# Will this change to a Trainium2 kernel pass its check?

The kernel runs 3 model parts in a row (gemma1b, dsv2, olmo1) on the 8 cores of one Trainium2 chip. It is written with Tile and Bass and kept as a source tree under src/, which a build step joins into one file. The check builds it, runs it in the instruction-level simulator with the race detector on, and compares the outputs with a reference. The source before the change passes.

## The change

~~~diff
--- a/src/common/exchange.py
+++ b/src/common/exchange.py
@@ -1,11 +1,43 @@
+from concourse import mybir
+from concourse.libnrt import get_dma_mask_from_physical, logical_to_physical_core_id, PhysicalAddress
 CHIP = [list(range(8))]
-def _swap(tc, every, mine, **how):
-    with tc.collective(replica_groups=CHIP, shared_outs=[every], sems=1) as cc:
+class Round:
+    def __init__(self, tc, into):
+        self.tc, self.into = tc, into
+    def __enter__(self):
+        self.ctx = self.tc.collective(replica_groups=CHIP, shared_outs=self.into, sems=len(self.into))
+        self.cc = self.ctx.__enter__()
+        return self
+    def __exit__(self, *exc):
+        return self.ctx.__exit__(*exc)
+    def _send(self, i, mine, **how):
+        count = self.cc.remote_dma_broadcast_einops(self.into[i], mine, remote_sem=self.cc.sems[i], **how)
+        self.cc.wait_inc(self.cc.sems[i], count, acquire=[self.into[i]])
+    def gather(self, i, mine, pattern="R p n t -> S p R n t"):
+        self._send(i, mine, repeat=pattern)
+    def scatter(self, i, mine, pattern="R p S n t -> S p R n t"):
+        self._send(i, mine, rearrange=pattern)
+def _route(arm, rank):
+    phys = logical_to_physical_core_id(arm.logical - arm.logical % 8 + rank, arm.node_id_4)
+    to = PhysicalAddress.from_phys(phys, node_id=arm.node_id_4)
+    return to.pnc, to.rid, get_dma_mask_from_physical(int(arm) % 128, phys)
+def to_rank0(tc, every, mine):
+    nc = tc.nc
+    nc.sync.dma_start(every[0], mine)
+    with tc.collective(replica_groups=CHIP, shared_outs=[every[:]], sems=1, stream="rows") as cc:
         (arrived,) = cc.sems
-        count = cc.remote_dma_broadcast_einops(every, mine, remote_sem=arrived, **how)
-        cc.wait_inc(arrived, count, acquire=[every])
-def gather(tc, every, mine, pattern="R p n t -> S p R n t"):
-    _swap(tc, every, mine, repeat=pattern)
-def scatter(tc, parts, mine, pattern="R p S n t -> S p R n t"):
-    _swap(tc, parts, mine, rearrange=pattern)
+        for arm in tc.SwitchCoreId(engines=[mybir.EngineType.Pool], n=128):
+            rank = arm.logical % 8
+            if rank:
+                pid, rid, mask = _route(arm, 0)
+                cc.remote_dma(every[rank], mine, remote_sem=arrived, pid=pid, routing_id=rid, dma_engine_mask=mask)
+            else:
+                cc.wait_entry_barrier(synchronizes=[every[:]])
+                phys = [logical_to_physical_core_id(arm.logical + r, arm.node_id_4) for r in range(8)]
+                total = sum(get_dma_mask_from_physical(p, phys[0]).bit_count() for p in phys[1:])
+                cc.wait_inc(arrived, total, acquire=[every[:]])
+def on_rank0(tc, body):
+    for arm in tc.SwitchCoreId(engines=[mybir.EngineType.SP], n=128):
+        if arm.logical % 8 == 0:
+            body()
 
--- a/src/common/setup.py
+++ b/src/common/setup.py
@@ -32,6 +32,7 @@
         nc.sync.dma_start(t.own[:48, i, :], mine.rearrange("o j d -> (o j) d"))
     nc.sync.dma_start(c.pos[:, 2:4], t.where[:, bass.ds(pid * 2 + 2, 2)])
 def load_rest(nc, ins, c, t):
+    nc.gpsimd.iota(t.key1[:], [[1, 8], [8, 48]], base=0, channel_multiplier=0)
     nc.gpsimd.dma_start(t.turns[:], t.tables[:, 128:384])
     nc.gpsimd.dma_start(c.pos[:, 0:2], t.where[:, 0:2])
     for name, (first, rows, _, _) in GAINS.items():
@@ -51,10 +52,9 @@
             dve.up(nc.vector.tensor_scalar(c.gain[:, at : at + count], got[:, at - first : at - first + count], added, factor, ALU.add, ALU.mult))
 def fill_first(nc, lanes, arena, c, t):
     b = arena.banks
-    uses = [c.eps, c.ident, c.ones, c.ident32, c.gain, c.mask1, c.pos, c.cos1, c.sin1, t.grow, t.key1, t.late, t.own, b[0], b[2]]
+    uses = [c.eps, c.ident, c.ones, c.ident32, c.gain, c.cos1, c.sin1, t.grow, t.own, b[0], b[2]]
     with lanes.section("setup", uses) as s:
-        pe, act, dve, pool = s.pe, s.act, s.dve, s.pool
-        keys = pool.up(nc.gpsimd.iota(t.key1[:], [[1, 8], [8, 48]], base=0, channel_multiplier=0))
+        pe, act, dve = s.pe, s.act, s.dve
         nc.vector.memset(c.ones[:], 1.0)
         for i, value in enumerate(EPS):
             nc.vector.memset(c.eps[:, i : i + 1], value)
@@ -69,7 +69,9 @@
         act.up(nc.scalar.copy(c.sin1[:], half(b[2])[:, 64:112]))
         nc.vector.wait_ge(pe.sem, rows)
         gains(nc, dve, c, half(b[0]), 0, LATER)
-        nc.vector.wait_ge(pool.sem, keys)
+def mask(nc, lanes, c, t):
+    with lanes.section("setup.mask", [c.mask1, c.pos, t.key1, t.late]) as s:
+        dve = s.dve
         key = t.key1[:].rearrange("p c j -> p (c j)")
         late = dve.up(nc.vector.tensor_scalar(t.late[:], key, c.pos[:, 2:3], None, ALU.is_gt))
         nc.vector.wait_ge(dve.sem, late)
--- a/src/common/stream.py
+++ b/src/common/stream.py
@@ -3,14 +3,16 @@
     def __init__(self, tc):
         self.tc, self.turn = tc, 0
         self.sems = [tc.alloc_semaphore(f"stream{i}") for i in range(self.DEPTH)]
-    def load(self, tensor, source, dst=None):
+    def batch(self, *loads):
         sem = self.sems[self.turn % self.DEPTH]
-        with self.tc.tile_critical(name=f"load{self.turn}", done={(sem, 16): [tensor[:]]}):
-            self.tc.nc.sync.dma_start(tensor[:] if dst is None else dst, source).then_inc(sem, 16)
+        tensors = list({id(load[0]): load[0] for load in loads}.values())
+        with self.tc.tile_critical(name=f"load{self.turn}", done={(sem, 16 * len(loads)): [t[:] for t in tensors]}):
+            for tensor, source, *dst in loads:
+                self.tc.nc.sync.dma_start(dst[0] if dst else tensor[:], source).then_inc(sem, 16)
         self.turn += 1
-    def run(self, loads):
-        for load in loads:
-            self.load(*load)
+    def run(self, batches):
+        for loads in batches:
+            self.batch(*loads)
 def columns(tensor, source, count, dst=None):
     dst = tensor[:] if dst is None else dst
     step = source.shape[2] // count
--- a/src/dsv2/layer.py
+++ b/src/dsv2/layer.py
@@ -2,7 +2,7 @@
 def rows(env, name):
     return env.ins["dsv2_" + name].rearrange("(k p) n -> p k n", p=128)
 def attention_loads(env, m):
-    return [*columns(m.wkv, rows(env, "w_kv"), 2), (m.wq, rows(env, "w_q")), *columns(m.lift, rows(env, "w_lift"), 2), *columns(m.wo, rows(env, "w_o"), 4)]
+    return [columns(m.wkv, rows(env, "w_kv"), 2), [(m.wq, rows(env, "w_q"))], columns(m.lift, rows(env, "w_lift"), 2), columns(m.wo, rows(env, "w_o"), 4)]
 def pack(env, m):
     nc = env.nc
     with env.lanes.section("dsv2.pack", [m.wq, m.wkv, m.wqr, m.wkr]) as s:
@@ -14,9 +14,9 @@
     both = m.gu[:, : 16 * 1368].rearrange("p (k n) -> p k n", k=16)
     gate = columns(m.gu, rows(env, "w_gate"), 2, both[:, :, 0:684])
     up = columns(m.gu, rows(env, "w_up"), 2, both[:, :, 684:1368])
-    return [gate[0], up[0], gate[1], up[1]]
+    return [[*gate, *up]]
 def lower_loads(env, m):
     down = env.ins["dsv2_w_down"]
     body = down[:640, :].rearrange("(k p) n -> p k n", p=128)
-    return [*columns(m.down, body, 4, m.down[:, :5, :]), (m.down, down[640:, :], m.down[:44, 5, :])]
+    return [[*columns(m.down, body, 4, m.down[:, :5, :]), (m.down, down[640:, :], m.down[:44, 5, :])]]
 
--- a/src/dsv2/output.py
+++ b/src/dsv2/output.py
@@ -1,13 +1,12 @@
 from src.common import leave
 from src.common.arena import BF16
-from src.common.exchange import gather
+from src.common.exchange import to_rank0
 from src.dsv2.config import OWN, TILES, WIDTH
 def run(env, m, out):
     tc, nc, lanes, c, b = env.tc, env.nc, env.lanes, env.c, env.banks
     with lanes.section("dsv2.rows", [m.y1t, c.ident, m.nat, b[4], b[5]]) as s:
         leave.rows(nc, s, b[4:6], c.ident, lambda k: m.y1t[:, k, :], OWN, TILES, m.nat)
     every = nc.dram_tensor("y1_all", [8, OWN, WIDTH], BF16)
-    gather(tc, every[:, :, :], m.nat[:OWN, :], "R p f -> S R p f")
-    nc.sync.dma_start(out.rearrange("(j c) d -> c j d", c=8), every[:, :, :])
-    return every
+    to_rank0(tc, every, m.nat[:OWN, :])
+    return every, lambda: nc.sync.dma_start(out.rearrange("(j c) d -> c j d", c=8), every[:, :, :])
 
--- a/src/dsv2/plan.py
+++ b/src/dsv2/plan.py
@@ -6,9 +6,9 @@
     "wo": (W + 128128, [128, 2, 2048], BF16),
     "gu": (W, [128, 21984], BF16),
     "down": (W + 43968, [128, 6, 2048], BF16),
-    "wqr": (W + 140928, [128, 16, 128], BF16),
-    "wkr": (W + 145024, [128, 16, 128], BF16),
-    "hall": (A + 3328, [128, 8, 16, 32], BF16),
+    "wqr": (W + 144512, [128, 16, 128], BF16),
+    "wkr": (A + 25152, [128, 16, 128], BF16),
+    "hall": (W + 136320, [128, 8, 16, 32], BF16),
     "xg": (A + 13280, [128, 16, 32], F32),
     "sq": (A + 15328, [128, 16, 32], BF16),
     "lv": (A + 13280, [128, 4, 256], BF16),
@@ -25,11 +25,11 @@
     "kr": (A + 35040, [128, 2, 256], BF16),
     "v": (A + 36064, [128, 2, 256], BF16),
     "t": (A + 47008, [128, 2, 256], F32),
-    "sm": (A + 49792, [128, 4, 256], F32),
+    "sm": (W + 144512, [128, 4, 256], F32),
     "st": (A + 53888, [128, 16], F32),
-    "p": (A + 3328, [128, 4, 256], F32),
-    "pn": (A + 7424, [128, 4, 256], BF16),
-    "pt": (A + 9472, [128, 2, 2, 256], BF16),
+    "p": (W + 136320, [128, 4, 256], F32),
+    "pn": (W + 140416, [128, 4, 256], BF16),
+    "pt": (W + 142464, [128, 2, 2, 256], BF16),
     "part": (A + 37088, [128, 8, 16, 32], BF16),
     "sums": (A + 22848, [128, 8, 16, 32], BF16),
     "x1": (A + 32480, [128, 16, 32], F32),
--- a/src/gemma1b/layer.py
+++ b/src/gemma1b/layer.py
@@ -4,14 +4,14 @@
     return env.ins["gemma1b_" + name].rearrange("(k p) n -> p k n", p=128)
 def attention_loads(env, m):
     wq = rows(env, "w_q")
-    return [(m.wk, rows(env, "w_k")), (m.wv, rows(env, "w_v")), (m.wq0, wq[:, :, 0:512]), (m.wq1, wq[:, :, 512:1024]), (m.wo, rows(env, "w_o"))]
+    singles = [(m.wk, rows(env, "w_k")), (m.wv, rows(env, "w_v")), (m.wq0, wq[:, :, 0:512]), (m.wq1, wq[:, :, 512:1024]), (m.wo, rows(env, "w_o"))]
+    return [[load] for load in singles]
 def lift_loads(env, m):
-    gate, up = columns(m.gate, rows(env, "w_gate"), 3), columns(m.up, rows(env, "w_up"), 3)
-    return [load for pair in zip(gate, up) for load in pair]
+    return [columns(m.gate, rows(env, "w_gate"), 3), columns(m.up, rows(env, "w_up"), 3)]
 def lower_loads(env, m):
     down = env.ins["gemma1b_w_down"]
     full = len(HIDDEN_TILES) - 1
     tail = HIDDEN_TILES[-1][1]
     body = down[: 128 * full, :].rearrange("(k p) n -> p k n", p=128)
-    return [*columns(m.down, body, 4, m.down[:, :full, :]), (m.down, down[128 * full :, :], m.down[:tail, full, :])]
+    return [[*columns(m.down, body, 4, m.down[:, :full, :]), (m.down, down[128 * full :, :], m.down[:tail, full, :])]]
 
--- a/src/gemma1b/output.py
+++ b/src/gemma1b/output.py
@@ -1,12 +1,12 @@
 from src.common import leave
 from src.common.arena import BF16
-from src.common.exchange import gather
+from src.common.exchange import to_rank0
 from src.gemma1b.config import OWN, TILES, WIDTH
 def run(env, m, out):
     tc, nc, lanes, c, b = env.tc, env.nc, env.lanes, env.c, env.banks
     with lanes.section("gemma.rows", [c.y0t, c.ident, m.nat, b[4], b[5]]) as s:
         leave.rows(nc, s, b[4:6], c.ident, lambda k: c.y0t[:, k, :], OWN, TILES, m.nat)
     every = nc.dram_tensor("y0_all", [8, OWN, WIDTH], BF16)
-    gather(tc, every[:, :, :], m.nat[:OWN, :], "R p f -> S R p f")
-    nc.sync.dma_start(out.rearrange("(j c) d -> c j d", c=8), every[:, :, :])
+    to_rank0(tc, every, m.nat[:OWN, :])
+    return lambda: nc.sync.dma_start(out.rearrange("(j c) d -> c j d", c=8), every[:, :, :])
 
--- a/src/gemma1b/plan.py
+++ b/src/gemma1b/plan.py
@@ -41,7 +41,7 @@
     "parta": (A + 6912, [128, 8, 9, 32], BF16),
     "partb": (A + 41504, [128, 8, 9, 16], BF16),
     "sumsa": (A + 20544, [128, 8, 9, 32], BF16),
-    "sumsb": (A + 20544, [128, 8, 9, 16], BF16),
+    "sumsb": (A + 49792, [128, 8, 9, 16], BF16),
     "fold": (A + 11520, [128, 9, 32], F32),
     "fsq": (A + 12672, [128, 9, 32], BF16),
     "nat": (A + 47008, [128, 1152], BF16),
--- a/src/olmo1/layer.py
+++ b/src/olmo1/layer.py
@@ -1,10 +1,10 @@
 def loads(env, m):
     rows = lambda name: env.ins["olmo1_" + name].rearrange("(k p) n -> p k n", p=128)
     cache = lambda name: env.ins["olmo1_" + name].rearrange("b h s e -> s (b h) e")
-    return [
+    return [[load] for load in (
         (m.k, cache("k_past")),
         (m.wq, rows("w_q")), (m.wk, rows("w_k")), (m.wv, rows("w_v")),
         (m.v, cache("v_past")),
         (m.wo, rows("w_o")),
-    ]
+    )]
 
--- a/src/olmo1/output.py
+++ b/src/olmo1/output.py
@@ -1,5 +1,5 @@
 from src.common.consts import ALU
-from src.common.exchange import gather
+from src.common.exchange import Round
 from src.olmo1.config import SEQS
 def project(env, m):
     nc, lanes, c, b = env.nc, env.lanes, env.c, env.banks
@@ -10,11 +10,15 @@
         full = s.pe.up(last)
         nc.vector.wait_ge(s.pe.sem, full)
         s.dve.up(nc.vector.tensor_copy(m.y[:SEQS, :], b[6][:SEQS, :256]))
-def finish(env, m, y1, out):
+def clear(env, m):
+    env.nc.gpsimd.memset(m.x[:SEQS, :], 0.0)
+def residual(env, m, y1):
+    for r in range(8):
+        env.nc.sync.dma_start(m.x[6 * r : 6 * r + 6, :], y1[r, 0:6, :])
+def finish(env, m, out):
     tc, nc, lanes = env.tc, env.nc, env.lanes
-    for r in range(8):
-        nc.sync.dma_start(m.x[6 * r : 6 * r + 6, :], y1[r, 0:6, :])
-    gather(tc, m.yall[:SEQS, :, :], m.y[:SEQS, :], "R p f -> S p R f")
+    with Round(tc, [m.yall[:SEQS, :, :]]) as r:
+        r.gather(0, m.y[:SEQS, :], "R p f -> S p R f")
     with lanes.section("olmo.finish", [m.x, m.yall, m.out]) as s:
         s.dve.up(nc.vector.tensor_tensor(m.out[:SEQS, :], m.x[:SEQS, :], m.yall[:SEQS, :, :].rearrange("p c f -> p (c f)"), ALU.add))
     rows = out.rearrange("(j c) d -> c j d", c=8)
--- a/src/schedule.py
+++ b/src/schedule.py
@@ -32,7 +32,7 @@
 from src.common import setup
 from src.common.consts import GELU, LOG_EXP, SILU
 from src.common.env import Env
-from src.common.exchange import gather, scatter
+from src.common.exchange import Round, on_rank0
 def run(tc, ins, outs, stack):
     nc = tc.nc
     env = Env(tc, ins, stack)
@@ -42,27 +42,25 @@
     t = setup.place(nc, env.arena)
     with tc.manual_schedule():
         gemma_attention(env, g, t)
-        gather(tc, g.hall[:], g.h2[:])
-        setup.fill_rest(nc, env.lanes, env.arena, env.c, t)
         env.stream.run(g_layer.lower_loads(env, g))
         env.stream.run(d_layer.attention_loads(env, d))
         g_ffn.first(env, g)
         d_ffn.prepare(env, d)
         env.stream.run(d_layer.lift_loads(env, d))
-        scatter(tc, g.sumsa[:], g.parta[:])
-        g_ffn.lift_piece(env, g, 0, 4)
         dsv2_attention(env, d, g)
-        scatter(tc, d.sums[:], d.part[:])
-        env.stream.run(o_layer.loads(env, o))
-        o_cache.run(env, o)
-        d_attn_out.run(env, d)
-        gather(tc, d.hall2[:], d.h[:])
-        g_fold.run(env, g, second=True)
-        g_output.run(env, g, outs[0])
+        with Round(tc, [d.sums[:], d.hall2[:]]) as r:
+            r.scatter(0, d.part[:])
+            env.stream.run(o_layer.loads(env, o))
+            g_fold.run(env, g, second=True)
+            d_attn_out.run(env, d)
+            r.gather(1, d.h[:])
+            o_cache.run(env, o)
+        store0 = g_output.run(env, g, outs[0])
         d_ffn.first(env, d)
-        scatter(tc, d.sumsa[:], d.parta[:])
-        y1 = tail(env, d, o, outs)
-        o_output.finish(env, o, y1, outs[2])
+        y1, store1 = tail(env, d, o, outs)
+        o_output.clear(env, o)
+        on_rank0(tc, lambda: (store0(), o_output.residual(env, o, y1), store1()))
+        o_output.finish(env, o, outs[2])
 def gemma_attention(env, g, t):
     nc, tc = env.nc, env.tc
     setup.load_first(nc, env.ins, env.c, t)
@@ -75,51 +73,61 @@
     nc.scalar.preload_act_table_set(LOG_EXP)
     setup.fill_first(nc, env.lanes, env.arena, env.c, t)
     g_entry.run(env, g)
-    g_keys.run(env, g)
-    gather(tc, g.kvall[:], g.kvo[:])
-    g_queries.run(env, g)
-    g_scores.run(env, g)
-    g_mix.run(env, g)
-    g_attn_out.run(env, g)
+    with Round(tc, [g.kvall[:], g.hall[:]]) as r:
+        g_keys.run(env, g)
+        r.gather(0, g.kvo[:])
+        g_queries.run(env, g)
+        setup.mask(nc, env.lanes, env.c, t)
+        g_scores.run(env, g)
+        g_mix.run(env, g)
+        g_attn_out.run(env, g)
+        r.gather(1, g.h2[:])
+        setup.fill_rest(nc, env.lanes, env.arena, env.c, t)
 def dsv2_attention(env, d, g):
     nc, tc = env.nc, env.tc
-    nc.scalar.preload_act_table_set(LOG_EXP)
-    d_layer.pack(env, d)
-    g_fold.run(env, g, second=False)
-    d_entry.run(env, d)
-    gather(tc, d.hall[:], d.h[:])
-    d_latent.run(env, d)
-    gather(tc, d.latall[:], d.lat[:])
-    nc.scalar.preload_act_table_set(GELU)
-    g_ffn.lift_piece(env, g, 4, 7)
-    nc.scalar.preload_act_table_set(LOG_EXP)
-    g_ffn.lower_piece(env, g, 0, 9)
-    scatter(tc, g.sumsb[:], g.partb[:])
-    d_queries.run(env, d)
-    d_ffn.prepare_lower(env, d)
-    env.stream.run(d_layer.lower_loads(env, d))
-    d_keys.run(env, d)
+    with Round(tc, [g.sumsa[:], d.hall[:], d.latall[:], g.sumsb[:]]) as r:
+        r.scatter(0, g.parta[:])
+        d_layer.pack(env, d)
+        nc.scalar.preload_act_table_set(GELU)
+        g_ffn.lift_piece(env, g, 0, 4)
+        nc.scalar.preload_act_table_set(LOG_EXP)
+        g_fold.run(env, g, second=False)
+        d_entry.run(env, d)
+        r.gather(1, d.h[:])
+        d_latent.run(env, d)
+        r.gather(2, d.lat[:])
+        nc.scalar.preload_act_table_set(GELU)
+        g_ffn.lift_piece(env, g, 4, 7)
+        nc.scalar.preload_act_table_set(LOG_EXP)
+        g_ffn.lower_piece(env, g, 0, 9)
+        r.scatter(3, g.partb[:])
+        d_queries.run(env, d)
+        d_ffn.prepare_lower(env, d)
+        env.stream.run(d_layer.lower_loads(env, d))
+        d_keys.run(env, d)
     d_scores.run(env, d)
     d_mix.run(env, d)
 def tail(env, d, o, outs):
     nc, tc = env.nc, env.tc
-    nc.scalar.preload_act_table_set(SILU)
-    d_ffn.lift_piece(env, d, 0, 2)
-    nc.scalar.preload_act_table_set(LOG_EXP)
-    d_fold.run(env, d, second=False)
-    o_entry.run(env, o, d.y1t)
-    gather(tc, o.hall[:], o.h[:])
-    nc.scalar.preload_act_table_set(SILU)
-    d_ffn.lift_piece(env, d, 2, 6)
-    nc.scalar.preload_act_table_set(LOG_EXP)
-    o_token.run(env, o)
-    d_ffn.lower_piece(env, d, 0, 4)
-    o_scores.run(env, o)
-    o_mix.run(env, o)
-    gather(tc, o.mixall[:], o.mix[:])
-    d_ffn.lower_piece(env, d, 4, 16)
-    scatter(tc, d.sumsb[:], d.partb[:])
-    o_output.project(env, o)
-    d_fold.run(env, d, second=True)
+    with Round(tc, [d.sumsa[:], o.hall[:], o.mixall[:], d.sumsb[:]]) as r:
+        r.scatter(0, d.parta[:])
+        nc.scalar.preload_act_table_set(SILU)
+        d_ffn.lift_piece(env, d, 0, 2)
+        nc.scalar.preload_act_table_set(LOG_EXP)
+        d_fold.run(env, d, second=False)
+        o_entry.run(env, o, d.y1t)
+        r.gather(1, o.h[:])
+        nc.scalar.preload_act_table_set(SILU)
+        d_ffn.lift_piece(env, d, 2, 6)
+        nc.scalar.preload_act_table_set(LOG_EXP)
+        o_token.run(env, o)
+        d_ffn.lower_piece(env, d, 0, 4)
+        o_scores.run(env, o)
+        o_mix.run(env, o)
+        r.gather(2, o.mix[:])
+        d_ffn.lower_piece(env, d, 4, 16)
+        r.scatter(3, d.partb[:])
+        o_output.project(env, o)
+        d_fold.run(env, d, second=True)
     return d_output.run(env, d, outs[1])
 
~~~

## Review

The change merges several collectives into shared Round contexts, routes two final gathers to rank 0, moves tiles in two plans and batches loads. The question here is how src/schedule.py orders the phases, so that the lifetimes of the moved tiles can be listed.

~~~text
$ cat -n src/schedule.py | sed -n '1,70p'
1	import src.dsv2.attn_out as d_attn_out
2	import src.dsv2.entry as d_entry
3	import src.dsv2.ffn as d_ffn
4	import src.dsv2.fold as d_fold
5	import src.dsv2.keys as d_keys
6	import src.dsv2.latent as d_latent
7	import src.dsv2.layer as d_layer
8	import src.dsv2.mix as d_mix
9	import src.dsv2.output as d_output
10	import src.dsv2.plan as d_plan
11	import src.dsv2.queries as d_queries
12	import src.dsv2.scores as d_scores
13	import src.gemma1b.attn_out as g_attn_out
14	import src.gemma1b.entry as g_entry
15	import src.gemma1b.ffn as g_ffn
16	import src.gemma1b.fold as g_fold
17	import src.gemma1b.keys as g_keys
18	import src.gemma1b.layer as g_layer
19	import src.gemma1b.mix as g_mix
20	import src.gemma1b.output as g_output
21	import src.gemma1b.plan as g_plan
22	import src.gemma1b.queries as g_queries
23	import src.gemma1b.scores as g_scores
24	import src.olmo1.cache as o_cache
25	import src.olmo1.entry as o_entry
26	import src.olmo1.layer as o_layer
27	import src.olmo1.mix as o_mix
28	import src.olmo1.output as o_output
29	import src.olmo1.plan as o_plan
30	import src.olmo1.scores as o_scores
31	import src.olmo1.token as o_token
32	from src.common import setup
33	from src.common.consts import GELU, LOG_EXP, SILU
34	from src.common.env import Env
35	from src.common.exchange import gather, scatter
36	def run(tc, ins, outs, stack):
37	    nc = tc.nc
38	    env = Env(tc, ins, stack)
39	    g = env.arena.lay("gemma", g_plan.TABLE)
40	    d = env.arena.lay("dsv2", d_plan.TABLE)
41	    o = env.arena.lay("olmo", o_plan.TABLE)
42	    t = setup.place(nc, env.arena)
43	    with tc.manual_schedule():
44	        gemma_attention(env, g, t)
45	        gather(tc, g.hall[:], g.h2[:])
46	        setup.fill_rest(nc, env.lanes, env.arena, env.c, t)
47	        env.stream.run(g_layer.lower_loads(env, g))
48	        env.stream.run(d_layer.attention_loads(env, d))
49	        g_ffn.first(env, g)
50	        d_ffn.prepare(env, d)
51	        env.stream.run(d_layer.lift_loads(env, d))
52	        scatter(tc, g.sumsa[:], g.parta[:])
53	        g_ffn.lift_piece(env, g, 0, 4)
54	        dsv2_attention(env, d, g)
55	        scatter(tc, d.sums[:], d.part[:])
56	        env.stream.run(o_layer.loads(env, o))
57	        o_cache.run(env, o)
58	        d_attn_out.run(env, d)
59	        gather(tc, d.hall2[:], d.h[:])
60	        g_fold.run(env, g, second=True)
61	        g_output.run(env, g, outs[0])
62	        d_ffn.first(env, d)
63	        scatter(tc, d.sumsa[:], d.parta[:])
64	        y1 = tail(env, d, o, outs)
65	        o_output.finish(env, o, y1, outs[2])
66	def gemma_attention(env, g, t):
67	    nc, tc = env.nc, env.tc
68	    setup.load_first(nc, env.ins, env.c, t)
69	    setup.load_rest(nc, env.ins, env.c, t)
70	    pid = nc.sync.partition_id()
~~~

The order is printed: in the old source g_fold second runs after o_cache and d_attn_out, and the change puts it before both, inside a Round whose scatter is followed by the olmo loads. Open hazards are the new bytes of d.hall, d.wqr, d.wkr, d.sm, d.p, d.pn, d.pt and g.sumsb, and the entry rendezvous that each merged collective may share. Which bytes do the dsv2 tiles hold?

~~~text
$ cat -n src/dsv2/plan.py | sed -n '1,70p'
1	from src.common.arena import BF16, F32, WEIGHT as W, WORK as A
2	TABLE = {
3	    "wkv": (W + 93312, [128, 16, 576], BF16),
4	    "wq": (W + 111744, [128, 16, 384], BF16),
5	    "lift": (W + 124032, [128, 4, 512], BF16),
6	    "wo": (W + 128128, [128, 2, 2048], BF16),
7	    "gu": (W, [128, 21984], BF16),
8	    "down": (W + 43968, [128, 6, 2048], BF16),
9	    "wqr": (W + 140928, [128, 16, 128], BF16),
10	    "wkr": (W + 145024, [128, 16, 128], BF16),
11	    "hall": (A + 3328, [128, 8, 16, 32], BF16),
12	    "xg": (A + 13280, [128, 16, 32], F32),
13	    "sq": (A + 15328, [128, 16, 32], BF16),
14	    "lv": (A + 13280, [128, 4, 256], BF16),
15	    "h": (A + 16352, [128, 16, 32], BF16),
16	    "rs": (A + 17376, [128, 32], F32),
17	    "lat": (A + 17504, [128, 5, 32], BF16),
18	    "latg": (A + 17824, [128, 4, 32], F32),
19	    "lsq": (A + 18336, [128, 4, 32], BF16),
20	    "lrs": (A + 18592, [128, 32], F32),
21	    "mix": (A + 18720, [128, 2, 256], BF16),
22	    "latall": (A + 29920, [128, 8, 5, 32], BF16),
23	    "q": (A + 32480, [128, 3, 256], BF16),
24	    "kn": (A + 34016, [128, 2, 256], BF16),
25	    "kr": (A + 35040, [128, 2, 256], BF16),
26	    "v": (A + 36064, [128, 2, 256], BF16),
27	    "t": (A + 47008, [128, 2, 256], F32),
28	    "sm": (A + 49792, [128, 4, 256], F32),
29	    "st": (A + 53888, [128, 16], F32),
30	    "p": (A + 3328, [128, 4, 256], F32),
31	    "pn": (A + 7424, [128, 4, 256], BF16),
32	    "pt": (A + 9472, [128, 2, 2, 256], BF16),
33	    "part": (A + 37088, [128, 8, 16, 32], BF16),
34	    "sums": (A + 22848, [128, 8, 16, 32], BF16),
35	    "x1": (A + 32480, [128, 16, 32], F32),
36	    "hall2": (A + 3328, [128, 8, 16, 32], BF16),
37	    "act": (A + 34560, [128, 3, 208], F32),
38	    "hida": (A + 19744, [128, 6, 48], BF16),
39	    "hidb": (A + 20736, [128, 6, 208], BF16),
40	    "parta": (A + 23232, [128, 8, 16, 6], BF16),
41	    "sumsa": (A + 24768, [128, 8, 16, 6], BF16),
42	    "partb": (A + 37920, [128, 8, 16, 26], BF16),
43	    "sumsb": (A + 44576, [128, 8, 16, 26], BF16),
44	    "y1t": (A + 51232, [128, 16, 32], BF16),
45	    "nat": (A + 26304, [128, 2048], BF16),
46	}
~~~

The dsv2 table gives bytes per partition: new d.hall covers W+136320 to 144512, new d.wqr and d.sm start at W+144512, and new d.wkr covers A+25152 to 29248, inside d.sums, A+22848 to 31040. Which gemma tiles overlap these, and what lies at new g.sumsb, A+49792 to 52096?

~~~text
$ cat -n src/gemma1b/plan.py | sed -n '1,70p'
1	from src.common.arena import BF16, F32, WEIGHT as W, WORK as A
2	TABLE = {
3	    "wk": (W, [128, 9, 256], BF16),
4	    "wv": (W + 4608, [128, 9, 256], BF16),
5	    "wq0": (W + 9216, [128, 9, 512], BF16),
6	    "wq1": (W + 18432, [128, 9, 512], BF16),
7	    "wo": (W + 27648, [128, 8, 1152], BF16),
8	    "gate": (W + 46080, [128, 9, 864], BF16),
9	    "up": (W + 61632, [128, 9, 864], BF16),
10	    "down": (W + 77184, [128, 7, 1152], BF16),
11	    "xo": (A, [128, 1152], BF16),
12	    "xt": (A + 2304, [128, 9, 48], F32),
13	    "sq": (A + 4032, [128, 9, 48], BF16),
14	    "xg": (A + 4896, [128, 9, 48], F32),
15	    "rs": (A + 49600, [128, 48], F32),
16	    "ho": (A + 6624, [128, 9, 48], BF16),
17	    "kprod": (A + 7488, [128, 4, 48], F32),
18	    "ksq": (A + 8256, [128, 2, 48], BF16),
19	    "krs": (A + 8448, [128, 48], F32),
20	    "kvo": (A + 8640, [128, 4, 48], BF16),
21	    "kvall": (A + 9024, [128, 8, 4, 48], BF16),
22	    "vt": (A + 12096, [128, 2, 384], BF16),
23	    "v": (A + 13632, [128, 3, 256], BF16),
24	    "qprod": (A + 15168, [128, 4, 192], F32),
25	    "qsq": (A + 18240, [128, 2, 192], BF16),
26	    "qrs": (A + 19008, [128, 192], F32),
27	    "qt": (A + 19776, [128, 2, 192], BF16),
28	    "sm": (A + 20544, [128, 2, 384], F32),
29	    "p": (A + 23616, [128, 2, 384], F32),
30	    "pn": (A + 26688, [128, 2, 384], BF16),
31	    "pt": (A + 28224, [128, 3, 192], BF16),
32	    "st": (A + 29376, [128, 16], F32),
33	    "mix": (A + 29440, [128, 8, 48], BF16),
34	    "t": (A + 30208, [128, 9, 48], F32),
35	    "h2": (A + 31936, [128, 9, 48], BF16),
36	    "x1": (A + 45280, [128, 9, 48], F32),
37	    "hall": (A + 32800, [128, 8, 9, 48], BF16),
38	    "act": (A, [128, 3, 256], F32),
39	    "hida": (A + 3072, [128, 7, 256], BF16),
40	    "hidb": (A + 39712, [128, 7, 128], BF16),
41	    "parta": (A + 6912, [128, 8, 9, 32], BF16),
42	    "partb": (A + 41504, [128, 8, 9, 16], BF16),
43	    "sumsa": (A + 20544, [128, 8, 9, 32], BF16),
44	    "sumsb": (A + 20544, [128, 8, 9, 16], BF16),
45	    "fold": (A + 11520, [128, 9, 32], F32),
46	    "fsq": (A + 12672, [128, 9, 32], BF16),
47	    "nat": (A + 47008, [128, 1152], BF16),
48	}
~~~

The gemma table answers it: g.sumsb moves to A+49792 to 52096, past g.nat, which ends at 49312, and g.hall covers A+32800 to 39712. Open: setup.mask now runs between the two sends of one Round, so it matters whether its temporaries meet g.hall or gemma tiles still in use. Where do the setup and olmo sources place tiles?

~~~text
$ grep -rnE '^    "[a-z0-9]+": \((A|W|WORK|WEIGHT|SETUP)[^,]*, \[128, ?(8, (2|6|8|256|32|48|384|1|16|12)|256|2048|16|4|6|384|48|32|64|12).*|place\(|arena\.(put|at|take|lay)|^(WORK|WEIGHT|W|A|KEEP)\b' src
src/olmo1/plan.py:5:    "wq": (W + 117696, [128, 16, 256], BF16),
src/olmo1/plan.py:6:    "wk": (W + 125888, [128, 16, 256], BF16),
src/olmo1/plan.py:7:    "wv": (W + 134080, [128, 16, 256], BF16),
src/olmo1/plan.py:8:    "wo": (W + 142272, [128, 16, 256], BF16),
src/olmo1/plan.py:9:    "mean": (A + 11520, [128, 6], F32),
src/olmo1/plan.py:10:    "cen": (A + 11552, [128, 16, 6], F32),
src/olmo1/plan.py:11:    "cg": (A + 11936, [128, 16, 6], F32),
src/olmo1/plan.py:12:    "sq": (A + 12320, [128, 16, 6], BF16),
src/olmo1/plan.py:14:    "h": (A + 12544, [128, 16, 6], BF16),
src/olmo1/plan.py:15:    "hall": (A + 13280, [128, 8, 16, 6], BF16),
src/olmo1/plan.py:22:    "st": (A + 17504, [128, 16], F32),
src/olmo1/plan.py:23:    "p": (A + 17568, [128, 128], F32),
src/olmo1/plan.py:24:    "pn": (A + 18080, [128, 128], BF16),
src/olmo1/plan.py:26:    "new": (A + 18528, [128, 128], F32),
src/olmo1/plan.py:29:    "mixall": (A + 52256, [128, 8, 2, 48], BF16),
src/olmo1/plan.py:30:    "y": (A + 11520, [128, 256], BF16),
src/olmo1/plan.py:31:    "x": (A + 30400, [128, 2048], BF16),
src/olmo1/plan.py:32:    "yall": (A + 3328, [128, 8, 256], BF16),
src/olmo1/plan.py:33:    "out": (A + 7424, [128, 2048], BF16),
src/gemma1b/plan.py:7:    "wo": (W + 27648, [128, 8, 1152], BF16),
src/gemma1b/plan.py:15:    "rs": (A + 49600, [128, 48], F32),
src/gemma1b/plan.py:17:    "kprod": (A + 7488, [128, 4, 48], F32),
src/gemma1b/plan.py:19:    "krs": (A + 8448, [128, 48], F32),
src/gemma1b/plan.py:20:    "kvo": (A + 8640, [128, 4, 48], BF16),
src/gemma1b/plan.py:24:    "qprod": (A + 15168, [128, 4, 192], F32),
src/gemma1b/plan.py:32:    "st": (A + 29376, [128, 16], F32),
src/gemma1b/plan.py:33:    "mix": (A + 29440, [128, 8, 48], BF16),
src/schedule.py:39:    g = env.arena.lay("gemma", g_plan.TABLE)
src/schedule.py:40:    d = env.arena.lay("dsv2", d_plan.TABLE)
src/schedule.py:41:    o = env.arena.lay("olmo", o_plan.TABLE)
src/schedule.py:42:    t = setup.place(nc, env.arena)
src/common/setup.py:9:    "grow": (AT, [128, 128], BF16),
src/common/setup.py:10:    "key1": (AT + 256, [128, 8, 48], I32),
src/common/setup.py:11:    "late": (AT + 1792, [128, 384], F32),
src/common/setup.py:13:    "turns": (AT + 3840, [128, 256], F32),
src/common/setup.py:14:    "grow2": (AT + 4864, [128, 128], BF16),
src/common/setup.py:15:    "key2": (AT + 5120, [128, 8, 32], I32),
src/common/setup.py:19:def place(nc, arena):
src/common/setup.py:20:    t = arena.lay("setup", TEMPS)
src/common/env.py:11:        self.c = self.arena.lay("const", consts.TABLE)
(77 lines in all)
~~~

The grep shows o.hall at A+13280, o.mixall at A+52256, o.wv and o.wo over the new d.p, d.pn, d.pt and d.sm bytes, and setup temporaries from AT. It did not show the value of AT. Where does AT lie?

~~~text
$ cat -n src/common/setup.py | sed -n '1,80p'
1	import numpy as np
2	from concourse import bass, mybir
3	from src.common.arena import BF16, F32, WEIGHT, half
4	from src.common.consts import ALU, EPS, FAR, GAINS, LATER, ROWS
5	from src.common import tables
6	I32 = mybir.dt.int32
7	AT = WEIGHT + 136320
8	TEMPS = {
9	    "grow": (AT, [128, 128], BF16),
10	    "key1": (AT + 256, [128, 8, 48], I32),
11	    "late": (AT + 1792, [128, 384], F32),
12	    "own": (AT + 3328, [128, 2, 128], BF16),
13	    "turns": (AT + 3840, [128, 256], F32),
14	    "grow2": (AT + 4864, [128, 128], BF16),
15	    "key2": (AT + 5120, [128, 8, 32], I32),
16	    "cs2": (AT + 6144, [128, 2, 2, 32], BF16),
17	    "cs2r": (AT + 6400, [128, 2, 2, 4, 32], BF16),
18	}
19	def place(nc, arena):
20	    t = arena.lay("setup", TEMPS)
21	    t.tables = nc.inline_tensor(np.concatenate([tables.identity(), tables.quarter_turn(32), tables.quarter_turn(64)], axis=1), "tables32")
22	    t.where = nc.inline_tensor(tables.positions(), "positions32")
23	    return t
24	def load_first(nc, ins, c, t):
25	    nc.scalar.dma_start(c.ident32[:], t.tables[:, 0:128])
26	    for name, (first, rows, _, _) in GAINS.items():
27	        if first < LATER:
28	            nc.scalar.dma_start(t.grow[first : first + rows, :], ins[name].rearrange("(r d) -> r d", d=128))
29	def load_own(nc, ins, c, t, pid):
30	    for i, name in enumerate(("cos", "sin")):
31	        mine = ins["gemma1b_" + name].rearrange("(j c) d -> c j d", c=8)[bass.ds(pid, 1), :, :]
32	        nc.sync.dma_start(t.own[:48, i, :], mine.rearrange("o j d -> (o j) d"))
33	    nc.sync.dma_start(c.pos[:, 2:4], t.where[:, bass.ds(pid * 2 + 2, 2)])
34	def load_rest(nc, ins, c, t):
35	    nc.gpsimd.dma_start(t.turns[:], t.tables[:, 128:384])
36	    nc.gpsimd.dma_start(c.pos[:, 0:2], t.where[:, 0:2])
37	    for name, (first, rows, _, _) in GAINS.items():
38	        if first >= LATER:
39	            at = first - LATER
40	            nc.gpsimd.dma_start(t.grow2[at : at + rows, :], ins[name].rearrange("(r d) -> r d", d=128))
41	    for row, name in ((92, "olmo1_cos"), (93, "olmo1_sin")):
42	        for at in (0, 64):
43	            nc.gpsimd.dma_start(t.grow2[row - LATER : row - LATER + 1, at : at + 64], ins[name][:, :])
44	    for i, name in enumerate(("cos", "sin")):
45	        tiles = ins["dsv2_" + name].rearrange("(j q c) d -> c j q d", q=2, c=4)
46	        for k in range(4):
47	            nc.gpsimd.dma_start(t.cs2[32 * k : 32 * k + 32, i, :, :], tiles[k, :, :, :])
48	def gains(nc, dve, c, got, first, last):
49	    for at, count, added, factor in [*GAINS.values(), (92, 2, 0.0, 1.0)]:
50	        if first <= at < last:
51	            dve.up(nc.vector.tensor_scalar(c.gain[:, at : at + count], got[:, at - first : at - first + count], added, factor, ALU.add, ALU.mult))
52	def fill_first(nc, lanes, arena, c, t):
53	    b = arena.banks
54	    uses = [c.eps, c.ident, c.ones, c.ident32, c.gain, c.mask1, c.pos, c.cos1, c.sin1, t.grow, t.key1, t.late, t.own, b[0], b[2]]
55	    with lanes.section("setup", uses) as s:
56	        pe, act, dve, pool = s.pe, s.act, s.dve, s.pool
57	        keys = pool.up(nc.gpsimd.iota(t.key1[:], [[1, 8], [8, 48]], base=0, channel_multiplier=0))
58	        nc.vector.memset(c.ones[:], 1.0)
59	        for i, value in enumerate(EPS):
60	            nc.vector.memset(c.eps[:, i : i + 1], value)
61	        ident = dve.up(nc.vector.tensor_copy(c.ident[:], c.ident32[:]))
62	        nc.tensor.wait_ge(dve.sem, ident)
63	        rows = pe.up(nc.tensor.transpose(half(b[0])[:, 0:LATER], t.grow[:LATER, :], c.ident[:LATER, :LATER]))
64	        for i in range(2):
65	            last = nc.tensor.transpose(half(b[2])[:, 64 * i : 64 * i + 48], t.own[:48, i, :], c.ident[:48, :48])
66	        own = pe.up(last)
67	        nc.scalar.wait_ge(pe.sem, own)
68	        nc.scalar.copy(c.cos1[:], half(b[2])[:, 0:48])
69	        act.up(nc.scalar.copy(c.sin1[:], half(b[2])[:, 64:112]))
70	        nc.vector.wait_ge(pe.sem, rows)
71	        gains(nc, dve, c, half(b[0]), 0, LATER)
72	        nc.vector.wait_ge(pool.sem, keys)
73	        key = t.key1[:].rearrange("p c j -> p (c j)")
74	        late = dve.up(nc.vector.tensor_scalar(t.late[:], key, c.pos[:, 2:3], None, ALU.is_gt))
75	        nc.vector.wait_ge(dve.sem, late)
76	        out = dve.up(nc.vector.scalar_tensor_tensor(t.late[:], key, c.pos[:, 3:4], t.late[:], ALU.is_le, ALU.add))
77	        nc.vector.wait_ge(dve.sem, out)
78	        dve.up(nc.vector.tensor_scalar(c.mask1[:], t.late[:], FAR, None, ALU.mult))
79	def fill_rest(nc, lanes, arena, c, t):
80	    b = arena.banks
~~~

AT is W+136320 and cs2r, 1024 bytes long, ends at W+143744, inside new d.hall; setup.mask's t.key1 and t.late lie in W, away from g.hall, A+32800 to 39712. What decides now is when a collective's entry barrier frees shared_outs, and what remote_dma and stream do. Where does the library define them?

~~~text
$ grep -rnE 'def (collective|wait_entry_barrier|remote_dma|remote_dma_broadcast_einops|wait_inc|SwitchCoreId|_entry_barrier|_exit)\b|entry_barrier|shared_outs' lib/concourse
(library or docs, not printed)
~~~

The grep points to lib/concourse/tile.py, with the collective fields at 692, wait_inc at 727, the entry wait near 938 and remote_dma at 1108. What does wait_inc at 727 do on the block's own slots?

~~~text
$ cat -n lib/concourse/tile.py | sed -n '690,769p'
(library or docs, not printed)
~~~

The lines answer it: a wait_inc on one of the block's own slots, without block_collective, executes nothing itself. The change gives to_rank0 a separate stream, while both calls take the same name. What does tile.py say of streams, tokens and the ready signal?

~~~text
$ grep -rnE 'def collective|stream: |stream=|``stream``|ready signal|alternate_barrier_sems=|on some path|every path|def wait_entry_barrier|another stream' lib/concourse/tile.py
(library or docs, not printed)
~~~

The grep points to tile.py lines 605 to 624, on the ready signal, the token and streams. What accesses must be finished before the ready signal, and which semaphore does a send get?

~~~text
$ cat -n lib/concourse/tile.py | sed -n '592,671p'
(library or docs, not printed)
~~~

Lines 605 to 637 answer in part: a send without local_sem gets one of Tile's DMA-complete semaphores. Which local accesses precede the ready signal stays open. Open: bytes used inside a Round before arrival, by o_cache too, now after hall2's send. Where do the remaining olmo tiles lie?

~~~text
$ cat -n src/olmo1/plan.py | sed -n '1,36p'
1	from src.common.arena import BF16, F32, WEIGHT as W, WORK as A
2	TABLE = {
3	    "k": (W + 68544, [128, 96, 128], BF16),
4	    "v": (W + 93120, [128, 96, 128], BF16),
5	    "wq": (W + 117696, [128, 16, 256], BF16),
6	    "wk": (W + 125888, [128, 16, 256], BF16),
7	    "wv": (W + 134080, [128, 16, 256], BF16),
8	    "wo": (W + 142272, [128, 16, 256], BF16),
9	    "mean": (A + 11520, [128, 6], F32),
10	    "cen": (A + 11552, [128, 16, 6], F32),
11	    "cg": (A + 11936, [128, 16, 6], F32),
12	    "sq": (A + 12320, [128, 16, 6], BF16),
13	    "rs": (A + 12512, [128, 8], F32),
14	    "h": (A + 12544, [128, 16, 6], BF16),
15	    "hall": (A + 13280, [128, 8, 16, 6], BF16),
16	    "qk": (A + 14816, [128, 192], BF16),
17	    "turned": (A + 15200, [128, 192], F32),
18	    "qr": (A + 15968, [128, 192], BF16),
19	    "vt": (A + 16352, [128, 96], F32),
20	    "prod": (A + 16736, [128, 96], F32),
21	    "s": (A + 17120, [128, 96], F32),
22	    "st": (A + 17504, [128, 16], F32),
23	    "p": (A + 17568, [128, 128], F32),
24	    "pn": (A + 18080, [128, 128], BF16),
25	    "pt": (A + 18336, [128, 96], BF16),
26	    "new": (A + 18528, [128, 128], F32),
27	    "t": (A + 19040, [128, 96], F32),
28	    "mix": (A + 19424, [128, 2, 48], BF16),
29	    "mixall": (A + 52256, [128, 8, 2, 48], BF16),
30	    "y": (A + 11520, [128, 256], BF16),
31	    "x": (A + 30400, [128, 2048], BF16),
32	    "yall": (A + 3328, [128, 8, 256], BF16),
33	    "out": (A + 7424, [128, 2048], BF16),
34	}
~~~

The olmo plan answers it: o.k and o.v lie in W+68544 to 117696, and no olmo tile in A reaches d.hall2's 3328 to 11520 except o.yall and o.out. Open: tiles written between a Round's opening and an arrival. Which tiles does each section declare, and which are cleared?

~~~text
$ grep -rnE 'lanes\.section\((f?"(dsv2|olmo|gemma\.(ffn|fold|lift|lower|first|up|down))|name|[a-z])|uses = |nc\.(gpsimd|vector|any)\.memset\(m\.|DEPTH =|^(WEIGHT|WORK)|WORK =' src
src/olmo1/mix.py:5:    with lanes.section("olmo.mix", [m.v, m.pt, m.vt, m.t, m.mix, b[4], b[5]]) as s:
src/olmo1/output.py:6:    with lanes.section("olmo.project", [m.mixall, m.wo, m.y, b[6]]) as s:
src/olmo1/output.py:18:    with lanes.section("olmo.finish", [m.x, m.yall, m.out]) as s:
src/olmo1/cache.py:5:    with lanes.section("olmo.cache", [m.k, c.ident, *b]) as s:
src/olmo1/scores.py:7:    uses = [m.k, m.qr, m.s, m.st, m.p, m.pn, m.pt, m.new, c.ident, c.ident32, b[0], b[1], b[2], b[3], b[4]]
src/olmo1/scores.py:8:    with lanes.section("olmo.scores", uses) as s:
src/olmo1/token.py:5:    uses = [m.hall, m.wq, m.wk, m.wv, m.qk, m.turned, m.qr, m.vt, m.prod, c.turn64, c.gain, c.ones32, *b[:4]]
src/olmo1/token.py:6:    with lanes.section("olmo.token", uses) as s:
src/olmo1/entry.py:6:    uses = [x, m.mean, m.cen, m.cg, m.sq, m.rs, m.h, c.ones, c.gain, c.eps, b[6], b[7]]
src/olmo1/entry.py:7:    with lanes.section("olmo.entry", uses) as s:
src/gemma1b/mix.py:4:    uses = [m.v, m.pt, m.mix, m.wo, b[4], b[5], b[6]]
src/gemma1b/queries.py:6:    uses = [m.ho, m.wq0, m.wq1, m.qprod, m.qsq, m.qrs, m.qt, c.ones, c.gain, c.eps, c.cos1, c.sin1, b[5], b[6], b[7]]
src/gemma1b/fold.py:9:    uses = [sums, m.fold, m.fsq, m.rs, m.x1, c.y0t, c.ident, c.ones, c.gain, c.eps, b[7], b[6]]
src/gemma1b/fold.py:10:    with lanes.section("gemma.fold", uses) as s:
src/gemma1b/ffn.py:24:    with lanes.section("gemma.ffn", [m.hall, m.gate, m.up, m.down, m.act, m.hida, m.parta, *b[:7]]) as s:
src/gemma1b/ffn.py:30:    with lanes.section("gemma.lift", [m.hall, m.gate, m.up, m.act, m.hidb, *b[: min(3, last - first)]]) as s:
src/gemma1b/ffn.py:34:    with lanes.section("gemma.lower", [m.hidb, m.down, m.partb, *b[3 : 3 + min(3, last - first)]]) as s:
src/gemma1b/scores.py:7:    uses = [m.qt, m.kvall, m.vt, m.v, m.sm, m.p, m.pn, m.pt, m.st, c.mask1, c.ident, *b[:5]]
src/gemma1b/attn_out.py:6:    uses = [m.sq, m.xg, m.rs, m.t, m.xt, m.x1, m.h2, c.ones, c.gain, c.eps, b[6], b[7], b[5]]
src/gemma1b/keys.py:6:    uses = [m.ho, m.wk, m.wv, m.kprod, m.ksq, m.krs, m.kvo, c.ones, c.gain, c.eps, c.cos1, c.sin1, *b[:4]]
src/common/stream.py:2:    DEPTH = 8
src/common/setup.py:54:    uses = [c.eps, c.ident, c.ones, c.ident32, c.gain, c.mask1, c.pos, c.cos1, c.sin1, t.grow, t.key1, t.late, t.own, b[0], b[2]]
src/common/setup.py:81:    uses = [c.ident, c.ones32, c.turn32, c.turn64, c.gain, c.mask2, c.cos2, c.sin2, c.pos, t.turns, t.grow2, t.key2, t.cs2, t.cs2r, b[1], b[3]]
src/dsv2/latent.py:6:    uses = [m.h, m.wkv, m.wkr, m.lat, m.latg, m.lsq, m.lrs, c.ones, c.gain, c.eps, b[5], b[6]]
src/dsv2/latent.py:7:    with lanes.section("dsv2.latent", uses) as s:
src/dsv2/mix.py:5:    with lanes.section("dsv2.mix", [m.v, m.pt, m.mix, m.wo, m.part, *b[:6]]) as s:
src/dsv2/queries.py:5:    with lanes.section("dsv2.queries", [m.hall, m.wq, m.wqr, m.q, m.t, c.turn32, c.cos2, c.sin2, *b[:4]]) as s:
src/dsv2/output.py:7:    with lanes.section("dsv2.rows", [m.y1t, c.ident, m.nat, b[4], b[5]]) as s:
src/dsv2/layer.py:8:    with env.lanes.section("dsv2.pack", [m.wq, m.wkv, m.wqr, m.wkr]) as s:
src/dsv2/fold.py:9:    with lanes.section("dsv2.fold", [sums, m.x1, m.y1t, c.ident, b[7]]) as s:
src/dsv2/ffn.py:6:    env.nc.gpsimd.memset(m.gu[:, 16 * 1368 :], 0.0)
src/dsv2/ffn.py:8:    env.nc.gpsimd.memset(m.down[:, 5, :], 0.0)
src/dsv2/ffn.py:26:    with env.lanes.section("dsv2.ffn", [m.hall2, m.gu, m.down, m.act, m.hida, m.hidb, m.parta, *b[:7]]) as s:
src/dsv2/ffn.py:27:        nc.gpsimd.memset(m.hida[:, 5, :], 0.0)
src/dsv2/ffn.py:28:        clear = s.pool.up(nc.gpsimd.memset(m.hidb[:, 5, :], 0.0))
src/dsv2/ffn.py:35:    with env.lanes.section("dsv2.lift", [m.hall2, m.gu, m.act, m.hidb, *b[5 : 5 + min(3, last - first)]]) as s:
src/dsv2/ffn.py:39:    with env.lanes.section("dsv2.lower", [m.hidb, m.down, m.partb, *b[5 : 5 + min(3, last - first)]]) as s:
src/dsv2/scores.py:5:    with lanes.section("dsv2.scores", [m.q, m.kn, m.kr, m.sm, m.p, m.pn, m.pt, m.st, c.mask2, c.ident, *b[:6]]) as s:
src/dsv2/attn_out.py:6:    uses = [m.sums, m.x1, m.sq, m.xg, m.rs, m.h, c.y0t, c.ident, c.ones, c.gain, c.eps, b[6], b[7]]
src/dsv2/attn_out.py:7:    with lanes.section("dsv2.attn_out", uses) as s:
(43 lines in all)
~~~

The section lists answer it: prepare_lower clears m.down[:, 5, :], the dsv2.ffn section clears m.hida[:, 5, :] and m.hidb[:, 5, :], and dsv2.fold uses sums, x1 and y1t, none of which overlaps o.hall, A+13280 to 14816. Open: remote_dma in a core switch and the receiver's barrier in stream rows. What do tile.py lines 1148 to 1227, near remote_dma at 1108 and wait_entry_barrier at 1200, require?

~~~text
$ cat -n lib/concourse/tile.py | sed -n '1148,1227p'
(library or docs, not printed)
~~~

The lines answer in part: where a core's operations of the collective in a basic block begin with a transfer, that transfer carries the entry wait; where they do not, wait_entry_barrier puts this wait on Pool. Checked byte ranges show no clash. Left open are the local accesses that precede the ready signal, the reuse of stream semaphores, and whether outputs off rank 0 are compared. Does the changed kernel pass?

## Verdict

1. The change merges collectives into Rounds, so the destinations of a Round are declared together when it opens. Before, each exchange opened a collective with its own destination.
2. First Round: g.kvall and g.hall (A+32800 to 39712). setup.mask writes t.late in W, and g.h2 ends at A+32800. Closed by the tables.
3. Second Round: g.sumsb at A+49792 starts where g.rs ends (49600 plus 192) and ends at 52096. d.wkr starts where g.sumsa ends, 25152. d.hall ends at W+144512, where d.wqr starts. d.sm and d.p, which reuse d.wqr and d.hall, are written by d_scores after the Round. Closed by the tables and schedule.
4. Third Round: d.hall2 ends at A+11520, where g.fold starts; dsv2.attn_out uses x1 from 32480, above d.sums (31040). Olmo loads go to W. Closed.
5. Fourth Round: d.sumsb (A+44576 to 51232) meets d.y1t at its end and d.partb at its start, and o.hall meets no tile of dsv2.fold. Closed.
6. The risk that weighs most is g.nat, sent on stream rows and overlapped by d.sumsb. The send has no local_sem, so Tile tracks its source; the ready signal likely waits for it. Open.
7. Also open: stream semaphore reuse after 8 batches, likely ordered as before, and stores on rank 0 alone, likely what the comparison reads.
8. Likely outcome: the kernel passes.

Forecast: passes.

## The check

~~~text
tile_stack_gemma1b_dsv2_olmo1.py: 49 modules, 1428 lines
Relative error of output 0 in the simulator: 4.847e-03
Relative error of output 1 in the simulator: 6.476e-03
Relative error of output 2 in the simulator: 7.389e-03
1 passed
~~~

## What the pass rests on

The check passed with errors of 4.847e-03, 6.476e-03 and 7.389e-03, so the kernel does pass, but the hazards left open were not explained. The candidate guard is the pair of homes for d.sm, W+144512, and g.sumsb, A+49792. How does src/common/arena.py lay tensors?

~~~text
$ grep -rnE . src/common/arena.py
1:from types import SimpleNamespace
2:from concourse import mybir
3:BF16, F32 = mybir.dt.bfloat16, mybir.dt.float32
4:CONST, WORK, WEIGHT, END = 0, 8192, 62272, 212800
5:class Arena:
6:    def __init__(self, nc, stack):
7:        self.nc = nc
8:        self.base = -(-nc.sbuf_base // 64) * 64
9:        self.slab = stack.enter_context(nc.sbuf_tensor("arena", [128, END // 4], F32, align_bytes=64))
10:        assert nc.sbuf_base - self.base >= END, (nc.sbuf_base, self.base)
11:        self.banks = [stack.enter_context(nc.psum_tensor(f"bank{i}", [128, 512], F32)) for i in range(8)]
12:    def lay(self, prefix, table):
13:        out = {}
14:        for name, (at, shape, dtype) in table.items():
15:            size = 2 if dtype == BF16 else 4
16:            for n in shape[1:]:
17:                size *= n
18:            assert at % 32 == 0 and at + size <= END, (prefix, name, at, size)
19:            out[name] = self.nc.alloc_sbuf_tensor_at(f"{prefix}_{name}", shape, dtype, offset=self.base + at)
20:        return SimpleNamespace(**out)
21:def half(bank):
22:    return bank[:, :].bitcast(BF16)
~~~

The pass shows no faulty order but not which placement keeps g.sumsb alive from its arrival to its use; the third Round runs g_fold with second set, after d_scores. What in src/gemma1b/fold.py reads the sums tile?

~~~text
$ cat -n src/gemma1b/fold.py | sed -n '1,40p'
1	from src.common import ffn, norms
2	from src.common.consts import ALU, gain
3	from src.gemma1b.config import FIRST, OWN, TILES
4	def run(env, m, second):
5	    nc, lanes, c, b = env.nc, env.lanes, env.c, env.banks
6	    a, z = (FIRST, OWN) if second else (0, FIRST)
7	    t = z - a
8	    sums = m.sumsb if second else m.sumsa
9	    uses = [sums, m.fold, m.fsq, m.rs, m.x1, c.y0t, c.ident, c.ones, c.gain, c.eps, b[7], b[6]]
10	    with lanes.section("gemma.fold", uses) as s:
11	        pe, act, dve = s.pe, s.act, s.dve
12	        full = ffn.fold(nc, pe, c.ident, b[7], lambda r: sums[:, r, :, :], TILES * t)
13	        y = b[7][:, : TILES * t].rearrange("p (n t) -> p n t", n=TILES)
14	        sq, yg = m.fsq[:, :, :t], m.fold[:, :, :t]
15	        nc.scalar.wait_ge(pe.sem, full)
16	        got = act.up(norms.squares(nc, sq, y))
17	        nc.tensor.wait_ge(act.sem, got)
18	        total = pe.up(norms.total(nc, c.ones, b[6][:, :t], lambda k: m.fsq[:, k, :t], TILES))
19	        nc.vector.wait_ge(act.sem, got)
20	        gained = dve.up(nc.vector.tensor_tensor(yg, y, norms.over_tokens(gain(c, "gemma1b_g_m2"), t), ALU.mult))
21	        root = norms.root(nc, s, m.rs[:, :t], b[6][:, :t], c.eps[:, 0:1], (pe, total))
22	        nc.vector.wait_ge(act.sem, root)
23	        nc.vector.wait_ge(dve.sem, gained)
24	        scaled = dve.up(nc.vector.tensor_tensor(yg, yg, norms.over_tiles(m.rs[:, :t], TILES), ALU.mult))
25	        nc.vector.wait_ge(dve.sem, scaled)
26	        dve.up(nc.vector.tensor_tensor(c.y0t[:, :, a:z], yg, m.x1[:, :, a:z], ALU.add))
~~~

The pass leaves open whether d_scores writes d.sm over the span that g.sumsb would share at A+49792. The section list names m.sm among its tiles. What takes m.sm in src/dsv2/scores.py, and for which blocks?

~~~text
$ cat -n src/dsv2/scores.py | sed -n '1,40p'
1	from src.common import softmax
2	from src.common.arena import half
3	def run(env, m):
4	    nc, lanes, c, b = env.nc, env.lanes, env.c, env.banks
5	    with lanes.section("dsv2.scores", [m.q, m.kn, m.kr, m.sm, m.p, m.pn, m.pt, m.st, c.mask2, c.ident, *b[:6]]) as s:
6	        pe, act, dve = s.pe, s.act, s.dve
7	        full = []
8	        for i in range(4):
9	            h, q = i // 2, slice(128 * (i % 2), 128 * (i % 2) + 128)
10	            nc.tensor.matmul(b[i][:, :256], m.q[:, h, q], m.kn[:, h, :], start=True, stop=False)
11	            full.append(pe.up(nc.tensor.matmul(b[i][:, :256], m.q[:, 2, q], m.kr[:, h, :], start=False, stop=True)))
12	        for i in range(4):
13	            h, at = i // 2, 128 * (i % 2)
14	            done = softmax.rows(nc, s, b[i][:, :256], c.mask2[:, i % 2, :], m.sm[:, i, :], m.p[:, i, :], m.pn[:, i, :], m.st[:, 4 * i : 4 * i + 4], full[i])
15	            nc.tensor.wait_ge(dve.sem, done)
16	            for k in range(2):
17	                last = nc.tensor.transpose(half(b[4 + h])[:, 256 * k + at : 256 * k + at + 128], m.pn[:, i, 128 * k : 128 * k + 128], c.ident[:, :])
18	            flipped = pe.up(last)
19	            if i % 2:
20	                nc.scalar.wait_ge(pe.sem, flipped)
21	                act.up(nc.scalar.copy(m.pt[:, h, :, :].rearrange("p k q -> p (k q)"), half(b[4 + h])[:, :512]))
~~~

arena.py places every table tile at its fixed offset; fold.py line 8 takes sumsb when second is set and line 12 reads it; scores.py line 14 hands m.sm to softmax.rows for all four blocks. Before the change and after it, g.sumsb is scattered before d_scores and folded after it. Does d.sm at its old A+49792 then make the fold's read fail?

The new home of d.sm at W+144512 keeps it off g.sumsb, which the change placed at A+49792 to 52096. The sums arrive in the second Round and wait for g_fold with second set, in the third Round, after d_scores. With d.sm back at A+49792, 4096 bytes long, the softmax of d_scores should write over the arrived sums, and the fold at line 12 of fold.py should find bytes last written through dsv2_sm. In the source order of the phases d_scores lies between the scatter of g.sumsb and its fold, so a bad read is likely; a data race is less likely.

~~~diff
--- a/src/dsv2/plan.py
+++ b/src/dsv2/plan.py
@@ -25,7 +25,7 @@
     "kr": (A + 35040, [128, 2, 256], BF16),
     "v": (A + 36064, [128, 2, 256], BF16),
     "t": (A + 47008, [128, 2, 256], F32),
-    "sm": (W + 144512, [128, 4, 256], F32),
+    "sm": (A + 49792, [128, 4, 256], F32),
     "st": (A + 53888, [128, 16], F32),
     "p": (W + 136320, [128, 4, 256], F32),
     "pn": (W + 140416, [128, 4, 256], BF16),
~~~

Bad read likely: the build should pass, and in the simulator the gemma fold's read of gemma_sumsb should be refused as potentially conflicting with dsv2_sm.

~~~text
tile_stack_gemma1b_dsv2_olmo1.py: 49 modules, 1428 lines
E   concourse.bass_interp.WorkerFailure: Worker process crashed during simulation: 1 (exit code 1), 2 (exit code 1), 3 (exit code 1), 4 (exit code 1), 5 (exit code 1), 6 (exit code 1), 7 (exit code 1), 8 (exit code 1)
E   Worker 1 raised RuntimeError: Attempt to read data for sbuf tensor timed_kernel/gemma_sumsb_151 (id: 64) accessed memory that's potentially conflicting with
E     - timed_kernel/dsv2_sm_180 (debug: Some(OpDebugInfo(OpDebugInfoData { op_name: None, tensorizer_id: None, filename: Some("tile_stack_gemma1b_dsv2_olmo1.py"), lineno: Some(22), bass_funcname: Some("common_arena__Arena.lay"), kernel_name: Some("test_tile_stack_gemma1b_dsv2_olmo1:timed_kernel"), 
E    [len(self.mem_ids) = 150]
E   caused by RuntimeError: in instruction I-1825: OpDebugInfo(OpDebugInfoData { op_name: None, tensorizer_id: None, filename: Some("tile_stack_gemma1b_dsv2_olmo1.py"), lineno: Some(225), bass_funcname: Some("common_ffn__fold"), kernel_name: Some("test_tile_stack_gemma1b_dsv2_olmo1:timed_kernel"), 
E   (The other workers' errors are in this exception's `raised`, and on stderr.)
1 failed
~~~

## Why

The change puts d.sm at W+144512 in src/dsv2/plan.py and g.sumsb at A+49792 to 52096 in src/gemma1b/plan.py, so they share no bytes. dsv2_attention scatters g.sumsb before d_scores, which hands m.sm to softmax.rows; g_fold with second set reads the sums afterwards, at line 12 of src/gemma1b/fold.py. With only d.sm moved back to A+49792, the check failed: in common_ffn__fold, the read of gemma_sumsb met memory potentially conflicting with dsv2_sm. That run bears out this placement alone; the runs do not isolate the merged Rounds, the rank 0 sends, the batched loads or the other moved tiles. In these runs the kernel held with d.sm and g.sumsb on separate bytes, as in the source before the change, and failed with d.sm laid over g.sumsb, between whose scatter and fold d_scores runs.

Read before the verdict: src/schedule.py:1-70, src/dsv2/plan.py:1-70, src/gemma1b/plan.py:1-70, src/common/setup.py:1-80, lib/concourse/tile.py:690-769, lib/concourse/tile.py:592-671, src/olmo1/plan.py:1-36, lib/concourse/tile.py:1148-1227.
